# Will this change to a Trainium2 kernel pass its check?

The kernel runs 4 model parts in a row (deberta, fastc, griffin, zamba) on the 8 cores of one Trainium2 chip. It is written with Tile and Bass and kept as a source tree under src/, which a build step joins into one file. The check builds it, runs it in the instruction-level simulator with the race detector on, and compares the outputs with a reference. The source before the change passes.

## The change

~~~diff
--- a/src/deberta/project.py
+++ b/src/deberta/project.py
@@ -30,9 +30,10 @@
         for i in range(6):
             turn_x(g, i, turned, laid_a, laid_d)
         pack(g, nc.vector, K, packed_d)
-        vectors.turn(g, d.rows, d.cols, COLS, 6, (turned, 7), listed)
         for j in range(2):
             project(g, j, (packed, packed_d), laid_a, laid_d, projected)
+            if j == 0:
+                vectors.turn(g, d.rows, d.cols, COLS, 6, (turned, 7), listed)
             finish(g, j, listed, projected, queried, keyed)
         nc.vector.wait_ge(queried, 2)
         nc.vector.tensor_copy(d.qb[:], d.qt[:, bass.ds(g.c.pid % 2 * 384, 384)]).then_inc(queried, 1)
--- a/src/schedule.py
+++ b/src/schedule.py
@@ -113,41 +113,41 @@
 def zamba(g):
     r, z, sp = g.griffin, g.zamba, g.nc.sync
     g.nc.gpsimd.memset(z.raw[:, :, 0:3], 0.0)
-    with Exchange(g.tc, [z.h[:], z.all_sums[:], r.parts1[:]]) as x:
+    y2 = g.y_all[2][:, :, :].rearrange("(h q p) r d -> h p q r d", h=2, p=128)
+    y3 = [g.y_all[3][q * 128 : (q + 1) * 128, :, :] for q in range(2)]
+    store = lambda i, rows: sp.dma_start(out=g.outs[i][rows, :], in_=g.y_all[i][rows, :, :].rearrange("t r d -> t (r d)"))
+    with Exchange(g.tc, [z.h[:], z.all_sums[:], y2[0], r.parts1[:]]) as x:
         gr_mlp.wide(g, 1)
         tables.fetch(g, ACT.Softplus)
         gr_mlp.add_up(g, 0)
         x.gather(0, r.yt0[:], "R p t -> S p R t")
         za_enter.squares(g, r.yt0)
         x.gather(1, z.sums[:], "R p q -> S p R q")
+        x.gather(2, r.y0[:], "R p q d -> S p q R d")
         gr_mlp.narrow(g, 1)
-        x.scatter(2, r.part1[:], "R p S t -> S p R t")
-    y2 = g.y_all[2][:, :, :].rearrange("(h q p) r d -> h p q r d", h=2, p=128)
-    with Exchange(g.tc, [y2[0], y2[1]]) as x:
-        za_enter.run(g)
-        gr_mlp.add_up(g, 1)
-        for h, y in enumerate((r.y0, r.y1)):
-            x.gather(h, y[:], "R p q d -> S p q R d")
+        x.scatter(3, r.part1[:], "R p S t -> S p R t")
+    za_close.residual(g)
     stream.hold(g, 5)
     for i in range(2):
         sp.dma_start(out=g.outs[i][:, :], in_=g.y_all[i][:, :, :].rearrange("r p f -> (r p) f"))
+    store(2, slice(0, 256))
+    za_enter.run(g)
+    gr_mlp.add_up(g, 1)
     za_mix.run(g)
-    za_close.residual(g)
-    sp.dma_start(out=g.outs[2][:, :], in_=g.y_all[2][:, :, :].rearrange("t r d -> t (r d)"))
-    flat = lambda t: t[:]
-    with Exchange(g.tc, [z.all_sums2[:], z.outs0[:], z.outs1[:]]) as x:
+    with Exchange(g.tc, [z.all_sums2[:], z.outs0[:], z.outs1[:], y2[1]]) as x:
         for q, out in enumerate((z.out0, z.out1)):
             za_close.project(g, q)
             if q == 0:
                 za_close.squares(g)
                 x.gather(0, z.sums2[:], "R p q -> S p R q")
             x.scatter(1 + q, out[:], "R p S c -> S p R c")
+        x.gather(3, r.y1[:], "R p q d -> S p q R d")
     za_close.root(g)
-    y3 = [g.y_all[3][q * 128 : (q + 1) * 128, :, :] for q in range(2)]
     with Exchange(g.tc, y3) as x:
         for q, y in enumerate((z.y0, z.y1)):
             za_close.finish(g, q)
             x.gather(q, y[:], "R p c -> S p R c")
+    store(2, slice(256, 512))
     for q in range(2):
-        sp.dma_start(out=g.outs[3][q * 128 : (q + 1) * 128, :], in_=y3[q].rearrange("t r d -> t (r d)"))
+        store(3, slice(q * 128, (q + 1) * 128))
 
~~~

## Review

The diff moves vectors.turn in src/deberta/project.py behind the first project call and regroups the gathers of r.y0 and r.y1 in zamba of src/schedule.py. Which engines, queues and semaphores do the functions around the first hunk use, and what do turned, listed and packed_d count there?

~~~text
$ cat -n src/deberta/project.py | sed -n '1,80p'
1	import concourse.bass as bass
2	from concourse import mybir
3	from src.common import clock, vectors
4	from src.common.arena import BF16, P
5	from src.deberta.config import D, E, KC
6	from src.deberta.plan import B_K, B_Q, COLS
7	Q, K, V = range(3)
8	ACT, ALU = mybir.ActivationFunctionType, mybir.AluOpType
9	def run(g):
10	    nc, d, arena = g.nc, g.deberta, g.arena
11	    turned, projected = g.sem.pe[:2]
12	    laid_a, keyed = g.sem.act[:2]
13	    laid_d, queried, listed, packed_d = g.sem.dve[:4]
14	    packed = g.sem.pool[0]
15	    done = {
16	        (turned, 7): [d.x0[:], d.x1[:], d.x2[:], d.rows[:], g.c.eye[:]],
17	        (laid_a, 3): [d.xt[:], *arena.held(4)],
18	        (laid_d, 3): [d.xt[:], *arena.held(5)],
19	        (packed, 4): [d.w[:], d.w_qkv[:]],
20	        (packed_d, 2): [d.w[:], d.w_qkv[:]],
21	        (projected, 4): [d.xt[:], d.w[:], g.c.ones[:]],
22	        (listed, 1): [d.cols[:], *arena.held(6)],
23	        (queried, 3): [d.qt[:], d.qb[:], d.cols[:], *arena.held(0, 2)],
24	        (keyed, 4): [d.ka[:], d.kb[:], d.cols[:], *arena.held(1, 3)],
25	    }
26	    with g.tc.tile_critical(name="de_project", done=done):
27	        pack(g, nc.gpsimd, Q, packed)
28	        pack(g, nc.gpsimd, V, packed)
29	        clock.keep(g, 0, 12)
30	        for i in range(6):
31	            turn_x(g, i, turned, laid_a, laid_d)
32	        pack(g, nc.vector, K, packed_d)
33	        vectors.turn(g, d.rows, d.cols, COLS, 6, (turned, 7), listed)
34	        for j in range(2):
35	            project(g, j, (packed, packed_d), laid_a, laid_d, projected)
36	            finish(g, j, listed, projected, queried, keyed)
37	        nc.vector.wait_ge(queried, 2)
38	        nc.vector.tensor_copy(d.qb[:], d.qt[:, bass.ds(g.c.pid % 2 * 384, 384)]).then_inc(queried, 1)
39	def pack(g, engine, n, packed):
40	    d = g.deberta
41	    w = d.w_qkv[:, n * 1152 : (n + 1) * 1152].rearrange("p (k m) -> p k m", k=KC)
42	    engine.tensor_copy(d.w[:, n, :, 0:E], w[:, :, bass.ds(g.c.pid % 2 * P, E)]).then_inc(packed, 1)
43	    engine.tensor_copy(d.w[:, n, :, E:P], w[:, :, E:P]).then_inc(packed, 1)
44	def turn_x(g, i, turned, laid_a, laid_d):
45	    nc, d = g.nc, g.deberta
46	    bank = g.arena.bank(4 + i % 2, BF16)[:, 0:D].rearrange("p (k t) -> p k t", k=KC)
47	    laid, engine, copy = (laid_d, nc.vector, nc.vector.tensor_copy) if i % 2 else (laid_a, nc.scalar, nc.scalar.copy)
48	    if i >= 2:
49	        nc.tensor.wait_ge(laid, i // 2)
50	    for k in range(KC):
51	        last = nc.tensor.transpose(bank[:, k, :], (d.x0, d.x1, d.x2)[i // 2][:, i % 2, :].rearrange("p (f k) -> p k f", k=KC)[:, k, :], g.c.eye[:])
52	    last.then_inc(turned, 1)
53	    engine.wait_ge(turned, i + 1)
54	    copy(d.xt[:, :, i * P : (i + 1) * P], bank).then_inc(laid, 1)
55	def project(g, j, packed, laid_a, laid_d, projected):
56	    pe, d = g.nc.tensor, g.deberta
57	    pe.wait_ge(laid_a, 2 + j)
58	    pe.wait_ge(laid_d, 1 + 2 * j)
59	    for n in range(2):
60	        pe.wait_ge(packed[n], 2)
61	        for k in range(KC):
62	            last = pe.matmul(g.arena.bank(2 * j + n)[:, 0:384], lhsT=d.w[:, n, k, :], rhs=d.xt[:, k, j * 384 : j * 384 + 384], start=k == 0, stop=k == KC - 1)
63	        last.then_inc(projected, 1)
64	def finish(g, j, listed, projected, queried, keyed):
65	    nc, d, half = g.nc, g.deberta, slice(j * 384, j * 384 + 384)
66	    for engine in (nc.vector, nc.scalar):
67	        engine.wait_ge(listed, 1)
68	    nc.vector.wait_ge(projected, 2 * j + 1)
69	    nc.vector.tensor_scalar(d.qt[:, half], g.arena.bank(2 * j)[:, 0:384], d.cols[:, B_Q : B_Q + 1], 0.125, ALU.add, ALU.mult).then_inc(queried, 1)
70	    nc.scalar.wait_ge(projected, 2 * j + 2)
71	    for k, lanes in ((d.ka, slice(0, E)), (d.kb, slice(E, P))):
72	        nc.scalar.activation(k[lanes, half], g.arena.bank(2 * j + 1)[lanes, 0:384], ACT.Identity, bias=d.cols[lanes, B_K : B_K + 1]).then_inc(keyed, 1)
~~~

The lines show run using PE, Activation, DVE and Pool semaphores; turned reaches 6 in turn_x with its seventh increment not shown, packed_d reaches 2 in pack, and listed gates both engines in finish. Where are vectors.turn, called in the first hunk, and the residual, y0, y1, all_sums and gather named in the second hunk set?

~~~text
$ grep -rnE 'def turn\(|def residual|def gather|def scatter|class Exchange|\by0\b|\by1\b|all_sums|parts1|part1\b|y_all' src
src/griffin/mlp.py:31:    w, hid, part = stream.slot(g, W_DOWN), *((r.hid0, r.part0), (r.hid1, r.part1))[h]
src/griffin/mlp.py:67:    parts, yt, y = ((r.parts0, r.yt0, r.y0), (r.parts1, r.yt1, r.y1))[h]
src/griffin/rows.py:7:def residual(g):
src/griffin/rows.py:8:    y1 = g.y_all[1][:, :, :].rearrange("r p f -> (r p) f")
src/griffin/rows.py:9:    g.nc.sync.dma_start(out=g.griffin.x[:], in_=y1[bass.ds(g.c.pid * OWN, OWN), :])
src/griffin/plan.py:52:    "part1": (47392, [P, KD, 256], BF16),
src/griffin/plan.py:54:    "parts1": (55584, [P, 8, 256], BF16),
src/griffin/plan.py:57:    "y0": (42656, [P, 2, P], BF16),
src/griffin/plan.py:58:    "y1": (27648, [P, 2, P], BF16),
src/schedule.py:25:    g.y_all = [dram("y0_all", [8, OWN, 768]), dram("y1_all", [8, OWN, 512]), dram("y2_all", [512, 8, 128]), dram("y3_all", [256, 8, 256])]
src/schedule.py:64:    with Exchange(g.tc, [g.y_all[0][:, :, :]]) as x:
src/schedule.py:84:    with Exchange(g.tc, [*(r.us[at, :, :] for at in lanes), g.y_all[1][:, :, :]]) as x:
src/schedule.py:116:    with Exchange(g.tc, [z.h[:], z.all_sums[:], r.parts1[:]]) as x:
src/schedule.py:124:        x.scatter(2, r.part1[:], "R p S t -> S p R t")
src/schedule.py:125:    y2 = g.y_all[2][:, :, :].rearrange("(h q p) r d -> h p q r d", h=2, p=128)
src/schedule.py:129:        for h, y in enumerate((r.y0, r.y1)):
src/schedule.py:133:        sp.dma_start(out=g.outs[i][:, :], in_=g.y_all[i][:, :, :].rearrange("r p f -> (r p) f"))
src/schedule.py:136:    sp.dma_start(out=g.outs[2][:, :], in_=g.y_all[2][:, :, :].rearrange("t r d -> t (r d)"))
src/schedule.py:138:    with Exchange(g.tc, [z.all_sums2[:], z.outs0[:], z.outs1[:]]) as x:
src/schedule.py:146:    y3 = [g.y_all[3][q * 128 : (q + 1) * 128, :, :] for q in range(2)]
src/schedule.py:148:        for q, y in enumerate((z.y0, z.y1)):
src/common/vectors.py:3:def turn(g, rows, cols, count, bank, turned, listed):
src/common/exchange.py:2:class Exchange:
src/common/exchange.py:10:    def scatter(self, i, src, pattern, view=None):
src/common/exchange.py:12:    def gather(self, i, src, pattern, view=None):
src/common/softmax.py:22:def turn(g, n, p, diag, width, parts, scaled, turned):
src/fastc/project.py:79:def turn(g, n, bank, ready, turned):
src/zamba/close.py:7:def residual(g):
src/zamba/close.py:8:    y2 = g.y_all[2][0:T, :, :].rearrange("(q p) r d -> p q (r d)", p=128)
src/zamba/close.py:45:    done = {(added, 2): [z.all_sums2[:]], (rooted, 1): [z.root2[:], g.c.root[:]]}
src/zamba/close.py:47:        root_of(g, z.all_sums2[:], z.root2[:], V, EPS, added, rooted)
src/zamba/close.py:51:    outs, y = ((z.outs0, z.y0), (z.outs1, z.y1))[q]
src/zamba/plan.py:29:    "all_sums": (2080, [P, 8, 2], F32),
src/zamba/plan.py:46:    "y0": (26112, [P, COLS], BF16),
src/zamba/plan.py:47:    "y1": (26624, [P, COLS], BF16),
src/zamba/plan.py:49:    "all_sums2": (27168, [P, 8, 2], F32),
src/zamba/enter.py:40:        (added, 5): [z.all_sums[:], z.root[:], z.diag[:]],
src/zamba/enter.py:112:    root_of(g, z.all_sums[:], z.root[:], IN, EPS, added, rooted)
~~~

The list shows griffin y1 at offset 27648 and y0 at 42656, griffin part1 at 47392, zamba y0 at 26112 and all_sums2 at 27168, and vectors.turn in src/common/vectors.py line 3; its body is not shown yet. Since the gather of r.y1 now comes after za_mix.run and za_close.project, which zamba tiles and widths lie around 27648?

~~~text
$ cat -n src/zamba/plan.py | sed -n '1,75p'
1	import concourse.bass as bass
2	from src.common.arena import BF16, F32, P
3	from src.common.stream import rows
4	from src.zamba.config import BLOCKS, COLS, HEADS, K, T, TAPS, V
5	G_A, G_O, TAP = 0, 16, 20
6	U_COLS = 1024
7	NCOLS = TAP + TAPS * BLOCKS
8	W_Z, W_U, W_O = 25, 27, 29
9	NEXT = 31
10	CONSTS = {
11	    "rows": (0, [64, P], BF16),
12	    "cols": (256, [P, NCOLS], F32),
13	    "skip": (448, [P, HEADS], BF16),
14	    "head": (480, [HEADS, 2], BF16),
15	    "rate": (512, [HEADS, 2], F32),
16	    "raw_dt": (544, [P, 2 * K, HEADS], BF16),
17	    "w_dt": (672, [P, K, HEADS], BF16),
18	    "tri": (736, [P, P], F32),
19	    "ones": (1248, [P, P], F32),
20	    "sel": (1760, [HEADS, HEADS, P], F32),
21	    "one": (3808, [HEADS, T], F32),
22	    "taps": (4832, [P, BLOCKS, TAPS, P], BF16),
23	}
24	END = 10976
25	WORK = {
26	    "scale": (0, [P, T], F32),
27	    "sq": (1024, [P, T], F32),
28	    "sums": (2048, [P, 2], F32),
29	    "all_sums": (2080, [P, 8, 2], F32),
30	    "root": (2144, [P, 2], F32),
31	    "diag": (2176, [P, 2, P], F32),
32	    "dt": (3200, [HEADS, 2, T], F32),
33	    "step": (5248, [HEADS, T], F32),
34	    "by": (6272, [P, 2, 2, HEADS], F32),
35	    "link": (6336, [P, T + 128], F32),
36	    "fade": (7872, [P, HEADS, T + 128], F32),
37	    "w": (14016, [P, 2, T + 128], BF16),
38	    "v": (15552, [P, HEADS, 2, P], BF16),
39	    "m": (18944, [P, 2, T], F32),
40	    "sq2": (20992, [P, HEADS, T], BF16),
41	    "mg0": (23040, [P, T], BF16),
42	    "mg1": (23552, [P, T], BF16),
43	    "mg2": (24064, [P, T], BF16),
44	    "mg3": (24576, [P, T], BF16),
45	    "x": (25088, [P, 2, COLS], BF16),
46	    "y0": (26112, [P, COLS], BF16),
47	    "y1": (26624, [P, COLS], BF16),
48	    "sums2": (27136, [P, 2], F32),
49	    "all_sums2": (27168, [P, 8, 2], F32),
50	    "root2": (27232, [P, 2], F32),
51	    "h": (29184, [P, 8, T], BF16),
52	    "raw": (33280, [P, BLOCKS, 3 + T], BF16),
53	    "u": (36416, [P, BLOCKS, T], BF16),
54	    "gate": (39488, [P, HEADS, T], BF16),
55	    "out0": (43296, [P, 8, COLS], BF16),
56	    "out1": (47392, [P, 8, COLS], BF16),
57	    "outs0": (51488, [P, 8, COLS], BF16),
58	    "outs1": (55584, [P, 8, COLS], BF16),
59	}
60	def loads(ins, pid):
61	    w = lambda n: ins["zamba_w_" + n]
62	    out = {}
63	    for h in range(2):
64	        out[W_Z + h] = [(i * 4 * 512, rows(w("z"), i * K + 4 * h, i * K + 4 * h + 4)) for i in range(2)]
65	        out[W_U + h] = []
66	        for i in range(2):
67	            part = rows(w("u"), i * K + 4 * h, i * K + 4 * h + 4)
68	            first = i * 4 * U_COLS
69	            out[W_U + h] += [(first, part[:, :, bass.ds(pid * 512, 512)], 0, U_COLS), (first + 512, part[:, :, V:], 0, U_COLS)]
70	        out[W_O + h] = [(0, rows(w("o"), 2 * h, 2 * h + 2))]
71	    return out
~~~

The grep placed y0, y1, part1 and parts1 in src/griffin/plan.py, lines 52 to 58, with P and KD not yet printed. With the later reader of r.y1 in src/schedule.py, which other griffin tiles share the byte ranges of r.y0 and r.y1?

~~~text
$ cat -n src/griffin/plan.py | sed -n '1,75p'
1	from src.common.arena import BF16, F32, P
2	from src.common.stream import rows
3	from src.griffin.config import CHUNKS, D, IN, KD, KF, KI, OWN, SIDE_BY_SIDE, T, TAIL, TAPS
4	B_Y, B_U, B_R, B_I, RATE, TAP = 0, 1, 2, 3, 4, 5
5	TAIL_COLS, RATE0 = 9, 18
6	G_M = 19
7	NCOLS = 27
8	W_IN, W_GATE, W_O, W_MLP, W_DOWN = 19, 20, 21, 23, 24
9	CONSTS = {
10	    "rows": (0, [P, P], BF16),
11	    "cols": (256, [P, NCOLS], F32),
12	    "half": (384, [P, 2], F32),
13	    "decay": (416, [P, 3], F32),
14	    "gain": (448, [P, 2, KI], BF16),
15	    "flat": (480, [P, 2 * SIDE_BY_SIDE + D], BF16),
16	    "taps": (2944, [P, TAPS, P], BF16),
17	    "tail_taps": (3968, [SIDE_BY_SIDE, TAPS, TAIL], BF16),
18	    "w_in_tail": (4288, [P, KI, SIDE_BY_SIDE], BF16),
19	    "w_gate_tail": (5120, [P, CHUNKS, SIDE_BY_SIDE], BF16),
20	}
21	END = 7200
22	WORK = {
23	    "hs": (0, [104, IN], BF16),
24	    "own": (1024, [P, KI, 96], BF16),
25	    "ss": (1792, [104, 4], F32),
26	    "x": (1856, [OWN, IN], BF16),
27	    "mixr": (2880, [P, CHUNKS, OWN], BF16),
28	    "sq2": (4160, [OWN, 2, IN], F32),
29	    "xh": (8256, [OWN, 2, D], BF16),
30	    "ht": (12352, [P, KD, OWN], BF16),
31	    "xt": (13376, [P, KD, OWN], BF16),
32	    "h": (14848, [P, 8, KI * 96], BF16),
33	    "act": (14848, [P, 2, 256], BF16),
34	    "hid0": (15872, [P, KF, 256], BF16),
35	    "hid1": (17408, [P, KF, 256], BF16),
36	    "us": (20992, [P, CHUNKS, T], BF16),
37	    "hs2": (20992, [P, 8, KD * OWN], BF16),
38	    "side": (31232, [P, T], BF16),
39	    "tail_side": (32256, [SIDE_BY_SIDE, T], BF16),
40	    "u": (33280, [P, 3 + T], BF16),
41	    "tail_u": (34336, [SIDE_BY_SIDE, 3 + T], BF16),
42	    "uc": (35392, [P, T], BF16),
43	    "tail_uc": (36416, [SIDE_BY_SIDE, T], BF16),
44	    "mix": (37440, [P, T], BF16),
45	    "tail_mix": (38464, [SIDE_BY_SIDE, T], BF16),
46	    "th": (39488, [SIDE_BY_SIDE, 2, 256], F32),
47	    "xts": (41632, [P, 8, OWN], BF16),
48	    "keep": (43296, [P, 2, T], F32),
49	    "gate": (47392, [P, 2, T], F32),
50	    "feed": (51488, [P, 2, T], F32),
51	    "part0": (43296, [P, KD, 256], BF16),
52	    "part1": (47392, [P, KD, 256], BF16),
53	    "parts0": (51488, [P, 8, 256], BF16),
54	    "parts1": (55584, [P, 8, 256], BF16),
55	    "yt0": (59680, [P, 256], BF16),
56	    "yt1": (60192, [P, 256], BF16),
57	    "y0": (42656, [P, 2, P], BF16),
58	    "y1": (27648, [P, 2, P], BF16),
59	}
60	def loads(ins):
61	    w = lambda n: ins["griffin_w_" + n]
62	    out = {W_IN: [], W_GATE: []}
63	    for i, n in enumerate("yu"):
64	        halves = w(n)[:, :].rearrange("(h p k) n -> h p (k n)", h=2, p=P)
65	        out[W_IN] += [((2 * i + h) * KI * 160, halves[h]) for h in range(2)]
66	    for i, n in enumerate("ri"):
67	        out[W_GATE] += by_chunks(w(n), 160, 0, CHUNKS, i * CHUNKS * 160)
68	    for h in range(2):
69	        out[W_O + h] = by_chunks(w("o"), D, 5 * h, 5, 0)
70	    out[W_MLP] = [(i * 8 * 384, rows(w("m" + n), 0, 8)) for i, n in enumerate(("gate", "up"))]
71	    out[W_DOWN] = [(0, rows(w("mdown"), 0, KF))]
72	    return out
73	def by_chunks(matrix, n, first, count, at):
74	    m = matrix[:, :].rearrange("(c q k) n -> c q (k n)", c=8, k=CHUNKS)[:, :, first * n : (first + count) * n]
75	    return [(at, m[:, 0:12, :], 0), (at, m[:, 12:16, :], 96)]
~~~

The grep placed residual in src/zamba/close.py at line 7, reading g.y_all[2][0:T], while the changed schedule calls it before the gather of r.y1 into y2[1]. Which queue carries the read, and what do project, squares and finish in the file use?

~~~text
$ cat -n src/zamba/close.py | sed -n '1,70p'
1	from concourse import bass, mybir
2	from src.common import stream
3	from src.zamba.config import COLS, D, EPS, HEADS, T, V
4	from src.zamba.enter import root_of
5	from src.zamba.plan import W_O
6	ACT, ALU = mybir.ActivationFunctionType, mybir.AluOpType
7	def residual(g):
8	    y2 = g.y_all[2][0:T, :, :].rearrange("(q p) r d -> p q (r d)", p=128)
9	    g.nc.sync.dma_start(out=g.zamba.x[:], in_=y2[:, :, bass.ds(g.c.pid % 4 * COLS, COLS)])
10	def squares(g):
11	    nc, z, bank = g.nc, g.zamba, g.arena.bank(4)[:, 0:2]
12	    summed, filed = g.sem.pe[0], g.sem.dve[0]
13	    done = {(summed, 1): [z.sq2[:], g.c.ones[:]], (filed, 1): [z.sums2[:], *g.arena.held(4)]}
14	    with g.tc.tile_critical(name="za_squares2", done=done):
15	        for q in range(2):
16	            for h in range(HEADS):
17	                last = nc.tensor.matmul(bank[:, q : q + 1], lhsT=z.sq2[:, h, q * 128 : (q + 1) * 128], rhs=g.c.ones[:, 0:1], start=h == 0, stop=h == HEADS - 1)
18	        last.then_inc(summed, 1)
19	        nc.vector.wait_ge(summed, 1)
20	        nc.vector.tensor_copy(z.sums2[:], bank).then_inc(filed, 1)
21	def project(g, q):
22	    nc, z = g.nc, g.zamba
23	    summed, moved, kept = g.sem.pe[0], g.sem.act[0], g.sem.dve[0]
24	    out, banks = ((z.out0, (0, 1, 2, 3)), (z.out1, (5, 6, 7, 4)))[q]
25	    w, mg = [stream.slot(g, W_O + i) for i in range(2)], (z.mg0, z.mg1, z.mg2, z.mg3)
26	    done = {
27	        (summed, 4): [*(t[:] for t in mg), *(s[:] for s in w)],
28	        (moved, 2): [out[:], *g.arena.held(banks[0], banks[2])],
29	        (kept, 2): [out[:], *g.arena.held(banks[1], banks[3])],
30	    }
31	    with g.tc.tile_critical(name=f"za_out{q}", done=done):
32	        for h in range(HEADS):
33	            for n in range(4):
34	                at = h % 2 * D + n * 512
35	                last = nc.tensor.matmul(g.arena.bank(banks[n]), lhsT=mg[h][:, q * 128 : (q + 1) * 128], rhs=w[h // 2][:, at : at + 512], start=h == 0, stop=h == HEADS - 1)
36	                if h == HEADS - 1:
37	                    last.then_inc(summed, 1)
38	        for n in range(4):
39	            engine, copy, sem = (nc.vector, nc.vector.tensor_copy, kept) if n % 2 else (nc.scalar, nc.scalar.copy, moved)
40	            engine.wait_ge(summed, n + 1)
41	            copy(out[:, 2 * n : 2 * n + 2, :], g.arena.bank(banks[n]).rearrange("p (s c) -> p s c", s=2)).then_inc(sem, 1)
42	def root(g):
43	    z = g.zamba
44	    added, rooted = g.sem.dve[0], g.sem.pool[0]
45	    done = {(added, 2): [z.all_sums2[:]], (rooted, 1): [z.root2[:], g.c.root[:]]}
46	    with g.tc.tile_critical(name="za_root2", done=done):
47	        root_of(g, z.all_sums2[:], z.root2[:], V, EPS, added, rooted)
48	def finish(g, q):
49	    nc, z = g.nc, g.zamba
50	    summed, closed = g.sem.pe[0], g.sem.dve[0]
51	    outs, y = ((z.outs0, z.y0), (z.outs1, z.y1))[q]
52	    total = g.arena.bank(2 * q)[:, 0:COLS]
53	    done = {(summed, 1): [outs[:], g.c.eye[:]], (closed, 1): [y[:], z.x[:], z.root2[:], *g.arena.held(2 * q)]}
54	    with g.tc.tile_critical(name=f"za_finish{q}", done=done):
55	        for c in range(8):
56	            last = nc.tensor.matmul(total, lhsT=g.c.eye[:], rhs=outs[:, c, :], start=c == 0, stop=c == 7)
57	        last.then_inc(summed, 1)
58	        nc.vector.wait_ge(summed, 1)
59	        nc.vector.scalar_tensor_tensor(y[:], total, z.root2[:, q : q + 1], z.x[:, q, :], ALU.mult, ALU.add).then_inc(closed, 1)
~~~

The grep showed the Exchange class in src/common/exchange.py at line 2 with scatter at line 10 and gather at line 12; the bodies were not shown. The changed blocks give an Exchange four destinations each and issue indices 2 and 3: what semaphore does each index use?

~~~text
$ cat -n src/common/exchange.py | sed -n '1,60p'
1	GROUP = [list(range(8))]
2	class Exchange:
3	    def __init__(self, tc, outs):
4	        self.outs, self.context = outs, tc.collective(replica_groups=GROUP, shared_outs=list(outs), sems=len(outs))
5	    def __enter__(self):
6	        self.cc = self.context.__enter__()
7	        return self
8	    def __exit__(self, *error):
9	        return self.context.__exit__(*error)
10	    def scatter(self, i, src, pattern, view=None):
11	        self._send(i, src, view, rearrange=pattern)
12	    def gather(self, i, src, pattern, view=None):
13	        self._send(i, src, view, repeat=pattern)
14	    def _send(self, i, src, view, **pattern):
15	        out = self.outs[i] if view is None else view
16	        inc = self.cc.remote_dma_broadcast_einops(out, src, remote_sem=self.cc.sems[i], **pattern)
17	        self.cc.wait_inc(self.cc.sems[i], inc, acquire=[self.outs[i]])
~~~

The diff showed the zamba function in src/schedule.py from line 113 on, with stream.hold between the exchanges, but not the whole order of calls that precede it. What runs before the two changed exchange blocks?

~~~text
$ cat -n src/schedule.py | sed -n '1,80p'
1	from concourse import mybir
2	from src.common import stream, tables
3	from src.common.arena import BF16, WORK, recut
4	from src.common.consts import Consts
5	from src.common.exchange import Exchange
6	from src.deberta import attend as de_attend, ffn as de_ffn, load as de_load, mix as de_mix, plan as de_plan, project as de_project
7	from src.deberta.config import HALO, OWN, ROWS
8	from src.fastc import attend as fc_attend, close as fc_close, conv as fc_conv, half as fc_half, load as fc_load, plan as fc_plan, project as fc_project
9	from src.griffin import enter as gr_enter, load as gr_load, mlp as gr_mlp, plan as gr_plan, recur as gr_recur, rows as gr_rows
10	from src.griffin.config import CHUNKS, MAIN, TAIL_AT
11	from src.zamba import close as za_close, enter as za_enter, load as za_load, mix as za_mix, plan as za_plan
12	ACT = mybir.ActivationFunctionType
13	def place(g):
14	    g.loads = de_plan.loads(g.ins) | fc_plan.loads(g.ins) | gr_plan.loads(g.ins)
15	    shift = lambda plan, by: {n: (at + by, *rest) for n, (at, *rest) in plan.items()}
16	    fc_at = max(de_plan.END, za_plan.END)
17	    gr_at = fc_at + fc_plan.END
18	    work = gr_at + gr_plan.END
19	    lay = lambda name, consts, at, plan: g.arena.lay(name, shift(consts, at) | shift(plan, work), WORK)
20	    g.deberta = lay("de", de_plan.CONSTS, 0, de_plan.WORK)
21	    g.fastc = lay("fc", fc_plan.CONSTS, fc_at, fc_plan.WORK)
22	    g.griffin = lay("gr", gr_plan.CONSTS, gr_at, gr_plan.WORK)
23	    g.zamba = lay("za", za_plan.CONSTS, 0, za_plan.WORK)
24	    dram = lambda name, shape: g.nc.dram_tensor(name, shape, BF16)
25	    g.y_all = [dram("y0_all", [8, OWN, 768]), dram("y1_all", [8, OWN, 512]), dram("y2_all", [512, 8, 128]), dram("y3_all", [256, 8, 256])]
26	def run(g):
27	    place(g)
28	    de_load.first(g)
29	    g.c = Consts(g.nc, g.arena)
30	    g.loads |= za_plan.loads(g.ins, g.c.pid)
31	    de_load.slots(g)
32	    de_load.run(g)
33	    fc_load.clear(g)
34	    gr_load.clear(g)
35	    fc_load.run(g)
36	    gr_load.run(g)
37	    deberta(g)
38	    fastc(g)
39	    griffin(g)
40	    zamba(g)
41	def deberta(g):
42	    d = g.deberta
43	    de_project.run(g)
44	    with Exchange(g.tc, [d.mixr[:]]) as x:
45	        de_attend.run(g)
46	        x.scatter(0, recut(d.mixt[:, 0:ROWS], [d.mixt[:].ap[0], [OWN, 8], [1, ROWS]]), "R p S a -> S p R a")
47	    tables.fetch(g, ACT.Gelu_apprx_tanh)
48	    de_mix.run(g)
49	    stream.feed(g, 5, 11, 1)
50	    fc_load.prepare(g)
51	    de_ffn.run(g)
52	    stream.feed(g, 12, 14)
53	    tables.fetch(g, ACT.Silu)
54	def fastc(g):
55	    d, f = g.deberta, g.fastc
56	    fc_half.run(g, 1)
57	    tables.fetch(g, ACT.Exp)
58	    za_load.run(g)
59	    with Exchange(g.tc, [f.kts[:], f.vs[0:OWN, :, :]]) as x:
60	        fc_project.keys(g)
61	        x.gather(0, f.own[:].rearrange("p k t -> p (k t)"), "R p f -> S p R f")
62	        x.gather(1, f.v[HALO : HALO + OWN, :], "R p f -> S p R f")
63	    fc_project.queries(g)
64	    with Exchange(g.tc, [g.y_all[0][:, :, :]]) as x:
65	        fc_attend.run(g)
66	        x.gather(0, d.y[HALO : HALO + OWN, :], "R p f -> S R p f")
67	    stream.feed(g, 15, 23, 2)
68	    tables.fetch(g, ACT.Sigmoid)
69	    fc_conv.run(g)
70	    stream.feed(g, 24, 25)
71	    fc_half.run(g, 2)
72	    stream.feed(g, 26, 26)
73	def griffin(g):
74	    f, r, sp = g.fastc, g.griffin, g.nc.sync
75	    for t in (r.u, r.tail_u):
76	        g.nc.gpsimd.memset(t[:, 0:3], 0.0)
77	    with Exchange(g.tc, [r.h[:]]) as x:
78	        fc_close.run(g)
79	        gr_enter.scale(g)
80	        x.gather(0, r.own[:].rearrange("p k t -> p (k t)"), "R p f -> S p R f")
~~~

The lines so far show that zamba tiles end at 27240 after root2 and resume at h, 29184, so griffin y1 at 27648 meets none; x at 25088 lies in the hs2 slot; residual reads only rows 0 to T on sync; each Exchange index has its own semaphore. The schedule's first 80 lines do not show the changed blocks. Where are hs2, hid, act, z.x and hold read or written?

~~~text
$ grep -rnE '\bhs2\b|z\.x\b|zamba\.x\b|r\.y[01]\b|\bhid[01]\b|def hold|def feed|def slot|hold\(|y2|tile_release|\.act\b|collective\(|raw_dt|r\.us\b' src
src/griffin/recur.py:11:    bent, raised, rooted = g.sem.act[:3]
src/griffin/recur.py:15:        (made, 6): [r.us[:], w[:], r.w_gate_tail[:], r.flat[:], g.c.ones[:], *arena.held(7)],
src/griffin/recur.py:41:            last = pe.matmul(out, lhsT=weights, rhs=r.us[:, k, cols(h)], start=k == 0, stop=i < 2 and k == CHUNKS - 1)
src/griffin/mlp.py:9:    made, bent, met = g.sem.pe[0], g.sem.act[0], g.sem.dve[0]
src/griffin/mlp.py:10:    w, hid = stream.slot(g, W_MLP), (r.hid0, r.hid1)[h]
src/griffin/mlp.py:12:        (made, 2 * KF): [r.hs2[:], w[:], *([g.c.ones[:], *arena.held(4)] if h == 0 else [])],
src/griffin/mlp.py:14:        (met, KF): [hid[:], r.act[:], *arena.held(0, 2)],
src/griffin/mlp.py:24:            nc.scalar.activation(r.act[:, f % 2, :], arena.bank(f % 2 * 2)[:, 0:HALF], ACT.Gelu_apprx_tanh).then_inc(bent, 1)
src/griffin/mlp.py:27:            nc.vector.tensor_tensor(hid[:, f, :], r.act[:, f % 2, :], arena.bank(f % 2 * 2 + 1)[:, 0:HALF], ALU.mult).then_inc(met, 1)
src/griffin/mlp.py:30:    summed, moved, kept = g.sem.pe[1], g.sem.act[1], g.sem.dve[1]
src/griffin/mlp.py:31:    w, hid, part = stream.slot(g, W_DOWN), *((r.hid0, r.part0), (r.hid1, r.part1))[h]
src/griffin/mlp.py:58:            last = pe.matmul(out, lhsT=w[:, at : at + 128], rhs=r.hs2[:, 4 * h : 4 * h + 4, k * OWN : (k + 1) * OWN], start=k == 0, stop=k == KD - 1)
src/griffin/mlp.py:65:    filed, written = g.sem.act[:2]
src/griffin/mlp.py:67:    parts, yt, y = ((r.parts0, r.yt0, r.y0), (r.parts1, r.yt1, r.y1))[h]
src/griffin/rows.py:13:    squared, halved, copied, filed = g.sem.act[:4]
src/griffin/plan.py:34:    "hid0": (15872, [P, KF, 256], BF16),
src/griffin/plan.py:35:    "hid1": (17408, [P, KF, 256], BF16),
src/griffin/plan.py:37:    "hs2": (20992, [P, 8, KD * OWN], BF16),
src/griffin/enter.py:11:    turned, (squared, filed), shrunk, rooted = g.sem.pe[0], g.sem.act[:2], g.sem.dve[0], g.sem.pool[0]
src/griffin/enter.py:37:    filed, sided = g.sem.act[:2]
src/griffin/load.py:31:    softened = g.sem.act[0]
src/deberta/project.py:12:    laid_a, keyed = g.sem.act[:2]
src/deberta/ffn.py:11:    lit = g.sem.act[0]
src/deberta/attend.py:11:    raised, moved, stored, filed = g.sem.act[:4]
src/deberta/load.py:31:def slots(g):
src/schedule.py:25:    g.y_all = [dram("y0_all", [8, OWN, 768]), dram("y1_all", [8, OWN, 512]), dram("y2_all", [512, 8, 128]), dram("y3_all", [256, 8, 256])]
src/schedule.py:84:    with Exchange(g.tc, [*(r.us[at, :, :] for at in lanes), g.y_all[1][:, :, :]]) as x:
src/schedule.py:87:            view = r.us[lanes[i], :, :].rearrange_multi_partition("(r q) k t -> r q k t", r=8)
src/schedule.py:102:    with Exchange(g.tc, [r.hs2[:], r.xts[:]]) as x:
src/schedule.py:125:    y2 = g.y_all[2][:, :, :].rearrange("(h q p) r d -> h p q r d", h=2, p=128)
src/schedule.py:126:    with Exchange(g.tc, [y2[0], y2[1]]) as x:
src/schedule.py:129:        for h, y in enumerate((r.y0, r.y1)):
src/schedule.py:131:    stream.hold(g, 5)
src/common/stream.py:21:def slot(g, n):
src/common/stream.py:23:def feed(g, first, last, calm=0):
src/common/stream.py:28:def hold(g, calm):
src/common/exchange.py:4:        self.outs, self.context = outs, tc.collective(replica_groups=GROUP, shared_outs=list(outs), sems=len(outs))
src/fastc/project.py:12:    filed = g.sem.act[0]
src/fastc/project.py:35:    filed = g.sem.act[0]
src/fastc/conv.py:12:    opened = g.sem.act[0]
(58 lines in all)
~~~

The earlier list showed vectors.turn at line 3 of src/common/vectors.py, called in the first hunk with bank 6 and (turned, 7). Its body is still open: which engine waits on which count, and does a wait there look for something that project now puts ahead on PE?

~~~text
$ cat -n src/common/vectors.py | sed -n '1,30p'
1	from concourse import mybir
2	MULT = mybir.AluOpType.mult
3	def turn(g, rows, cols, count, bank, turned, listed):
4	    sem, value = turned
5	    out = g.arena.bank(bank, rows.dtype)[:, 0:count]
6	    g.nc.tensor.transpose(out, rows[0:count, :], g.c.eye[0:count, 0:count]).then_inc(sem, 1)
7	    g.nc.vector.wait_ge(sem, value)
8	    g.nc.vector.tensor_copy(cols[:, 0:count], out).then_inc(listed, 1)
~~~

vectors.turn transposes on PE into bank 6 and has DVE wait for turned at 7, then DVE adds to listed; project adds nothing to turned. The hazards are that x and y1 lie in hs2's range, the queue order, the early residual, and outs1 over parts1. The grep, cut at 40 of 58 lines, showed hs2 in a done entry at mlp.py line 12 and read at line 58. Is line 58 reached after residual?

~~~text
$ cat -n src/griffin/mlp.py | sed -n '7,84p'
7	def wide(g, h):
8	    nc, r, arena = g.nc, g.griffin, g.arena
9	    made, bent, met = g.sem.pe[0], g.sem.act[0], g.sem.dve[0]
10	    w, hid = stream.slot(g, W_MLP), (r.hid0, r.hid1)[h]
11	    done = {
12	        (made, 2 * KF): [r.hs2[:], w[:], *([g.c.ones[:], *arena.held(4)] if h == 0 else [])],
13	        (bent, KF): [],
14	        (met, KF): [hid[:], r.act[:], *arena.held(0, 2)],
15	    }
16	    with g.tc.tile_critical(name=f"gr_wide{h}", done=done):
17	        if h == 0:
18	            clock.keep(g, 4, 28)
19	        for f in range(KF):
20	            widen(g, h, f, made, met)
21	            nc.scalar.wait_ge(made, 2 * f + 1)
22	            if f >= 2:
23	                nc.scalar.wait_ge(met, f - 1)
24	            nc.scalar.activation(r.act[:, f % 2, :], arena.bank(f % 2 * 2)[:, 0:HALF], ACT.Gelu_apprx_tanh).then_inc(bent, 1)
25	            nc.vector.wait_ge(made, 2 * f + 2)
26	            nc.vector.wait_ge(bent, f + 1)
27	            nc.vector.tensor_tensor(hid[:, f, :], r.act[:, f % 2, :], arena.bank(f % 2 * 2 + 1)[:, 0:HALF], ALU.mult).then_inc(met, 1)
28	def narrow(g, h):
29	    nc, r, arena = g.nc, g.griffin, g.arena
30	    summed, moved, kept = g.sem.pe[1], g.sem.act[1], g.sem.dve[1]
31	    w, hid, part = stream.slot(g, W_DOWN), *((r.hid0, r.part0), (r.hid1, r.part1))[h]
32	    done = {
33	        (summed, KD): [hid[:], w[:]],
34	        (moved, KD // 2): [part[:], *arena.held(4, 6)],
35	        (kept, KD // 2): [part[:], *arena.held(5, 7)],
36	    }
37	    with g.tc.tile_critical(name=f"gr_narrow{h}", done=done):
38	        for j in range(KD):
39	            out = arena.bank(4 + j % 4)[:, 0:HALF]
40	            engine, copy, sem = (nc.vector, nc.vector.tensor_copy, kept) if j % 2 else (nc.scalar, nc.scalar.copy, moved)
41	            if j >= 4:
42	                nc.tensor.wait_ge(sem, (j - 4) // 2 + 1)
43	            for f in range(KF):
44	                last = nc.tensor.matmul(out, lhsT=w[:, f * D + j * 128 : f * D + j * 128 + 128], rhs=hid[:, f, :], start=f == 0, stop=f == KF - 1)
45	                if h == 1 and j == f == 0:
46	                    stream.free(g, W_MLP, last)
47	            last.then_inc(summed, 1)
48	            engine.wait_ge(summed, j + 1)
49	            copy(part[:, j, :], out).then_inc(sem, 1)
50	def widen(g, h, f, made, met):
51	    pe, r, w = g.nc.tensor, g.griffin, stream.slot(g, W_MLP)
52	    if f >= 2:
53	        pe.wait_ge(met, f - 1)
54	    for i in range(2):
55	        out = g.arena.bank(f % 2 * 2 + i)[:, 0:HALF]
56	        for k in range(KD):
57	            at = (i * KD + k) * 384 + f * 128
58	            last = pe.matmul(out, lhsT=w[:, at : at + 128], rhs=r.hs2[:, 4 * h : 4 * h + 4, k * OWN : (k + 1) * OWN], start=k == 0, stop=k == KD - 1)
59	            if h == f == i == k == 0:
60	                stream.arrived(g, last)
61	        last.then_inc(made, 1)
62	def add_up(g, h):
63	    nc, r, arena = g.nc, g.griffin, g.arena
64	    summed, turned = g.sem.pe[:2]
65	    filed, written = g.sem.act[:2]
66	    total, bank = arena.bank(0)[:, 0:HALF], arena.bank(2, BF16)[:, 0:HALF].rearrange("p (q d) -> p q d", q=2)
67	    parts, yt, y = ((r.parts0, r.yt0, r.y0), (r.parts1, r.yt1, r.y1))[h]
68	    done = {
69	        (summed, 1): [parts[:], r.xts[:]],
70	        (filed, 1): [yt[:], *arena.held(0)],
71	        (turned, 1): [yt[:], g.c.eye[:]],
72	        (written, 1): [y[:], *arena.held(2)],
73	    }
74	    with g.tc.tile_critical(name=f"gr_sum{h}", done=done):
75	        first = nc.tensor.matmul(total, lhsT=g.c.eye[:], rhs=r.xts[:, 4 * h : 4 * h + 4, :], start=True, stop=False)
76	        if h == 1:
77	            stream.free(g, W_DOWN, first)
78	        for c in range(8):
79	            last = nc.tensor.matmul(total, lhsT=g.c.eye[:], rhs=parts[:, c, :], start=False, stop=c == 7)
80	        last.then_inc(summed, 1)
81	        nc.scalar.wait_ge(summed, 1)
82	        nc.scalar.copy(yt[:], total).then_inc(filed, 1)
83	        nc.tensor.wait_ge(filed, 1)
84	        for q in range(2):
~~~

The earlier grep placed hold at line 28 and slot at line 21 of src/common/stream.py, and the diff moves za_enter.run and add_up(g, 1) from before stream.hold(g, 5) to after it. Which queue does hold use, does it wait for anything, and does it touch the slots that za_enter or za_close read?

~~~text
$ cat -n src/common/stream.py | sed -n '1,50p'
1	from types import SimpleNamespace
2	from src.common.arena import BF16, P, WEIGHTS, recut
3	UNIT = 2048
4	TURNS = 8
5	PLACES = (
6	    (0, 2, ()), (2, 3, ()), (5, 3, ()), (8, 3, ()), (11, 3, ()), (14, 3, ()),
7	    (17, 3, ()), (20, 3, ()), (23, 2, ()), (25, 2, ()), (0, 2, (0,)), (2, 2, (1,)),
8	    (4, 3, (1, 2)), (7, 3, (2, 3)), (10, 1, (3,)), (11, 2, (4,)), (13, 2, (4, 5)), (15, 2, (5,)),
9	    (17, 2, (6,)), (19, 2, (6, 7)), (21, 2, (7,)), (23, 3, (8, 9)), (0, 3, (10, 11)), (3, 3, (11, 12)),
10	    (6, 2, (12, 13)), (8, 2, (13,)), (10, 2, (14, 15)), (12, 4, (15, 16, 17)), (16, 4, (17, 18, 19)), (20, 2, (19, 20)),
11	    (22, 2, (20, 21)),
12	)
13	def ring(nc, tc, arena):
14	    put = lambda n, first, units: arena.put(f"load{n}", [P, units * UNIT], BF16, WEIGHTS[0] + first * UNIT * 2)
15	    return SimpleNamespace(
16	        slots=[put(n, first, units) for n, (first, units, _) in enumerate(PLACES)],
17	        landed=[tc.alloc_semaphore(f"landed{i}") for i in range(TURNS)],
18	        freed=[tc.alloc_semaphore(f"freed{i}") for i in range(TURNS)],
19	        calm=tc.alloc_semaphore("calm"),
20	    )
21	def slot(g, n):
22	    return g.ring.slots[n]
23	def feed(g, first, last, calm=0):
24	    for n in range(first, last + 1):
25	        load(g, n, g.loads[n], calm)
26	def free(g, n, reader):
27	    reader.then_inc(g.ring.freed[n % TURNS], 1)
28	def hold(g, calm):
29	    sem = g.sem.small[0]
30	    with g.tc.tile_critical(name=f"hold{calm}", done={(sem, 1): []}):
31	        g.nc.sync.wait_ge(g.ring.calm, calm)
32	        g.nc.sync.sem_inc(sem, 1)
33	def arrived(g, first):
34	    first.then_inc(g.ring.calm, 1)
35	def load(g, n, pieces, calm):
36	    sp, tensor = g.nc.sync, slot(g, n)
37	    landed = g.ring.landed[n % TURNS]
38	    with g.tc.tile_critical(name=f"load{n}", done={(landed, 16 * len(pieces)): [tensor[:]]}):
39	        if calm:
40	            sp.wait_ge(g.ring.calm, calm)
41	        for m in PLACES[n][2]:
42	            sp.wait_ge(g.ring.freed[m % TURNS], m // TURNS + 1)
43	        for first, view, *rest in pieces:
44	            lane, step = (*rest, 0)[:2] if rest else (0, view.shape[-1])
45	            lanes, runs = view.shape[0], [[step, view.shape[1]]] if len(view.shape) == 3 else []
46	            if runs and not step:
47	                lanes, runs = lanes * view.shape[1], []
48	            out = tensor[lane : lane + lanes, first : first + 1]
49	            sp.dma_start(out=recut(out, [out.ap[0], *runs, [1, view.shape[-1]]]), in_=view).then_inc(landed, 16)
50	def rows(w, lo, hi):
~~~

src/common/exchange.py showed that each Exchange opens tc.collective with shared_outs and that each send ends in wait_inc with acquire on its own destination. What do the pages in docs say about when a destination counts as free on the other cores?

~~~text
$ grep -rnE 'shared_outs|collective\(|wait_inc|acquire=|remote_dma_broadcast' docs
(library or docs, not printed)
~~~

mlp.py line 58 is inside widen, which wide calls before residual. hold waits on sync for calm at 5 and touches no slot. Still open is where the fifth calm increment lies, since line 60 shows just one. Does the changed kernel pass?

## Verdict

1. The change puts vectors.turn behind project 0, sends y0 in zamba's first exchange and y1 in its second, and issues residual before za_enter.
2. deberta: project (lines 57-63) waits for laid_a, laid_d, packed and packed_d, which earlier code raises, and adds nothing to turned. turn still makes increment 7 and uses bank 6, while project 0 uses banks 0 and 1. finish waits for listed at line 67. Closed.
3. y1 must live longer: 27648 + 2*128*2 = 28160. zamba root2 ends at 27232 + 2*4 = 27240 and h starts at 29184. Closed within that plan.
4. x is 25088 to 26112, inside hs2's range. hs2 is read at mlp.py line 58 inside widen, traced before residual, and wide lists hs2 in done at line 12. Closed, if Tile orders overlapping ranges as it likely does.
5. residual reads rows 0 to T. x has two blocks of 128 rows, so these are the 256 rows of y2[0], acquired by exchange.py line 17. Closed.
6. outs1 shares 55584 with parts1; add_up(1) lists parts1 in done (line 69) and is traced before the exchange that shares outs1. Likely closed.
7. Weightiest risk, open: za_enter may wait at entry for stores behind hold(5). If za_enter itself made the fifth calm increment, this could deadlock. Likely passes.

Forecast: passes.

## The check

~~~text
tile_stack_deberta_fastc_griffin_zamba.py: 42 modules, 2265 lines
Relative error of output 0 in the simulator: 3.128e-03
Relative error of output 1 in the simulator: 4.645e-03
Relative error of output 2 in the simulator: 7.458e-03
Relative error of output 3 in the simulator: 8.663e-03
1 passed
~~~

## What the pass rests on

The check passed, with all four outputs within 8.7e-03 relative error; a pass does not show whether the fifth calm increment comes before hold(5) or which tile choice matters. Where does src call stream.arrived and hold, the point left open, and which code writes zamba's mg tiles, which lie below griffin y1 at 27648?

~~~text
$ grep -rnE 'arrived\(|hold\(g|\bmg[0-3]\b' src
src/griffin/recur.py:45:                stream.arrived(g, last)
src/griffin/mlp.py:60:                stream.arrived(g, last)
src/deberta/mix.py:40:                stream.arrived(g, last)
src/schedule.py:130:    stream.hold(g, 5)
src/common/stream.py:28:def hold(g, calm):
src/common/stream.py:33:def arrived(g, first):
src/fastc/attend.py:53:            stream.arrived(g, last)
src/zamba/mix.py:17:        (gained, 1): [z.mg0[:]],
src/zamba/mix.py:18:        (gained, 2): [z.mg1[:]],
src/zamba/mix.py:19:        (gained, 3): [z.mg2[:]],
src/zamba/mix.py:20:        (gained, HEADS): [z.mg3[:], z.m[:], z.cols[:]],
src/zamba/mix.py:51:    out = (z.mg0, z.mg1, z.mg2, z.mg3)[h]
src/zamba/close.py:25:    w, mg = [stream.slot(g, W_O + i) for i in range(2)], (z.mg0, z.mg1, z.mg2, z.mg3)
src/zamba/plan.py:41:    "mg0": (23040, [P, T], BF16),
src/zamba/plan.py:42:    "mg1": (23552, [P, T], BF16),
src/zamba/plan.py:43:    "mg2": (24064, [P, T], BF16),
src/zamba/plan.py:44:    "mg3": (24576, [P, T], BF16),
src/zamba/enter.py:97:            stream.arrived(g, last)
~~~

The list shows five calls of arrived, in recur.py, mlp.py, mix.py of deberta, attend.py and zamba enter.py line 97, so the fifth may come from za_enter, which now follows hold(5); mg is written in src/zamba/mix.py. In what part of za_enter does line 97 stand, and how is that section opened?

~~~text
$ cat -n src/zamba/enter.py | sed -n '28,106p'
28	    nc, z, arena = g.nc, g.zamba, g.arena
29	    made, swept, spreads, timed, linked, turned = g.sem.pe[:6]
30	    curved, softened, faded = g.sem.act[:3]
31	    added, scaled, stepped, masked, gapped, valued = g.sem.dve[:6]
32	    rooted = g.sem.pool[0]
33	    slots = [stream.slot(g, n) for n in (W_U, W_U + 1, W_Z, W_Z + 1)]
34	    done = {
35	        (made, 1 + BLOCKS + HEADS): [z.h[:], z.w_dt[:], *(s[:] for s in slots)],
36	        (swept, BLOCKS): [z.raw[:], z.taps[:]],
37	        (spreads, 3): [z.ones[:], g.c.ones[:], z.sel[:], z.dt[:]],
38	        (curved, BLOCKS + 1): [z.u[:], z.gate[:]],
39	        (softened, 1): [z.rate[:]],
40	        (added, 5): [z.all_sums[:], z.root[:], z.diag[:]],
41	        (rooted, 1): [g.c.root[:]],
42	        (scaled, 1 + BLOCKS + HEADS): [z.scale[:], z.gate[:], *arena.held(0)],
43	        (timed, 1): [g.c.eye32[:]],
44	        (stepped, 3): [z.step[:], z.one[:]],
45	        (linked, 1): [],
46	        (masked, 3): [z.link[:], z.tri[:], *arena.held(2)],
47	        (gapped, 2 * HEADS): arena.held(6, 7),
48	        (faded, HEADS): [z.fade[:]],
49	        (turned, HEADS): [g.c.eye[:]],
50	        (valued, 2 * HEADS): [z.v[:], z.by[:], *arena.held(4, 5)],
51	    }
52	    with g.tc.tile_critical(name="za_in", done=done):
53	        clock.keep(g, 7, 8)
54	        for n in range(4):
55	            make(g, n, slots, made, scaled)
56	        scales(g, added, rooted, spreads)
57	        take(g, 0, made, scaled)
58	        nc.scalar.wait_ge(scaled, 1)
59	        nc.scalar.activation(z.dt[:, 0, :], z.dt[:, 0, :], ACT.Softplus, bias=z.rate[:, 0:1]).then_inc(softened, 1)
60	        for n in range(1, 1 + BLOCKS + HEADS):
61	            take(g, n, made, scaled)
62	            if n <= BLOCKS:
63	                sweep(g, n - 1, swept, scaled, curved)
64	            if n + 3 <= BLOCKS + HEADS:
65	                make(g, n + 3, slots, made, scaled)
66	            if n == 3:
67	                steps(g, softened, stepped, timed)
68	            if n == 4:
69	                links.links(g, curved, linked, masked)
70	            if n == 5:
71	                by_position(g, timed, stepped)
72	                links.spread(g, stepped, spreads)
73	            if 5 <= n < 5 + HEADS:
74	                links.gaps(g, n - 5, spreads, gapped)
75	            if n > BLOCKS:
76	                links.values(g, n - 1 - BLOCKS, curved, turned, valued)
77	                links.fade(g, n - 1 - BLOCKS, gapped, faded)
78	        nc.scalar.wait_ge(scaled, 1 + BLOCKS + HEADS)
79	        nc.scalar.activation(z.gate[:], z.gate[:], ACT.Silu).then_inc(curved, 1)
80	def bank_of(g, n):
81	    return g.arena.bank((n - 1) % 3)[:, 0:T] if n else g.arena.bank(3)[0:HEADS, 0:T]
82	def make(g, n, slots, made, scaled):
83	    pe, z = g.nc.tensor, g.zamba
84	    if n >= 4:
85	        pe.wait_ge(scaled, n - 2)
86	    for k in range(K):
87	        if n == 0:
88	            w = z.w_dt[:, k, :]
89	        elif n <= BLOCKS:
90	            at = k % 4 * U_COLS + ORDER[n - 1] * 128
91	            w = slots[k // 4][:, at : at + 128]
92	        else:
93	            at = k % 4 * 512 + (n - 1 - BLOCKS) * 128
94	            w = slots[2 + k // 4][:, at : at + 128]
95	        last = pe.matmul(bank_of(g, n), lhsT=w, rhs=z.h[:, k, :], start=k == 0, stop=k == K - 1)
96	        if n == k == 0:
97	            stream.arrived(g, last)
98	    last.then_inc(made, 1)
99	def take(g, n, made, scaled):
100	    dve, z = g.nc.vector, g.zamba
101	    scale = z.scale[:] if n else z.scale[0:HEADS, :]
102	    if n == 0:
103	        out = z.dt[:, 0, :]
104	    elif n <= BLOCKS:
105	        out = z.raw[:, ORDER[n - 1], 3:]
106	    else:
~~~

The list shows mg0 to mg3 in the done entries of src/zamba/mix.py and chosen at line 51. Which engine writes them there, and does the section name any other tile, so that a griffin y1 laid over an mg tile would be overwritten before its gather?

~~~text
$ cat -n src/zamba/mix.py | sed -n '8,66p'
8	    squared, gained = g.sem.act[:2]
9	    weighed, skipped = g.sem.dve[:2]
10	    gated = g.sem.pool[0]
11	    done = {
12	        (weighed, HEADS): [z.fade[:], z.link[:]],
13	        (mixed, HEADS): [z.v[:], z.w[:]],
14	        (skipped, HEADS): [z.u[:], z.skip[:], *arena.held(6, 7)],
15	        (gated, HEADS): [z.gate[:]],
16	        (squared, HEADS): [z.sq2[:]],
17	        (gained, 1): [z.mg0[:]],
18	        (gained, 2): [z.mg1[:]],
19	        (gained, 3): [z.mg2[:]],
20	        (gained, HEADS): [z.mg3[:], z.m[:], z.cols[:]],
21	    }
22	    with g.tc.tile_critical(name="za_mix", done=done):
23	        for s in range(HEADS + 1):
24	            if s < HEADS:
25	                weigh(g, s, mixed, weighed)
26	                mix(g, s, weighed, skipped, mixed)
27	            if s:
28	                finish(g, s - 1, mixed, skipped, gated, squared, gained)
29	def weigh(g, h, mixed, weighed):
30	    dve, z = g.nc.vector, g.zamba
31	    if h >= 2:
32	        dve.wait_ge(mixed, h - 1)
33	    dve.tensor_tensor(z.w[:, h % 2, :], z.fade[:, h, :], z.link[:], ALU.mult).then_inc(weighed, 1)
34	def mix(g, h, weighed, skipped, mixed):
35	    pe, z = g.nc.tensor, g.zamba
36	    bank = g.arena.bank(6 + h % 2)[:, 0:T]
37	    pe.wait_ge(weighed, h + 1)
38	    if h >= 2:
39	        pe.wait_ge(skipped, h - 1)
40	    pe.matmul(bank, lhsT=z.v[:, h, 0, :], rhs=z.w[:, h % 2, 0:T], start=True, stop=False)
41	    pe.matmul(bank[:, 128:], lhsT=z.v[:, h, 1, :], rhs=z.w[:, h % 2, T:], start=False, stop=True).then_inc(mixed, 1)
42	def finish(g, h, mixed, skipped, gated, squared, gained):
43	    nc, z, m = g.nc, g.zamba, g.zamba.m[:, h % 2, :]
44	    nc.vector.wait_ge(mixed, h + 1)
45	    if h >= 2:
46	        nc.vector.wait_ge(squared, h - 1)
47	    nc.vector.scalar_tensor_tensor(m, z.u[:, h, :], z.skip[:, h : h + 1], g.arena.bank(6 + h % 2)[:, 0:T], ALU.mult, ALU.add).then_inc(skipped, 1)
48	    nc.gpsimd.wait_ge(skipped, h + 1)
49	    nc.gpsimd.tensor_tensor(m, m, z.gate[:, h, :], ALU.mult).then_inc(gated, 1)
50	    nc.scalar.wait_ge(gated, h + 1)
51	    out = (z.mg0, z.mg1, z.mg2, z.mg3)[h]
52	    nc.scalar.activation(out[:], m, ACT.Copy, scale=z.cols[:, G_O + h : G_O + h + 1]).then_inc(gained, 1)
53	    nc.scalar.activation(z.sq2[:, h, :], m, ACT.Square).then_inc(squared, 1)
~~~

Line 97 is in the za_in section's first make; za_mix writes mg2 with the scalar engine at line 52 and names no griffin y1. The counts of the arrived loops in recur.py, mix.py of deberta and attend.py were not shown, so the fifth increment stays unplaced. How does src/common/arena.py make tiles, so that two tiles over the same bytes would either wait for a slot or overwrite each other?

~~~text
$ cat -n src/common/arena.py | sed -n '1,60p'
1	from types import SimpleNamespace
2	from concourse import bass, mybir
3	BF16 = mybir.dt.bfloat16
4	F32 = mybir.dt.float32
5	SIZE = {BF16: 2, F32: 4}
6	P = 128
7	CONSTS = (16512, 16512 + 5632)
8	WEIGHTS = (CONSTS[1], CONSTS[1] + 9 * 12288)
9	WORK = (WEIGHTS[1], 229344)
10	class Arena:
11	    def __init__(self, nc):
12	        self.nc, self.at, self.first, self.placed = nc, {}, {}, {}
13	        self.slab = nc.alloc_sbuf_tensor("slab", [P, (WORK[1] - CONSTS[0]) // 4], F32)
14	        self.pairs = [nc.alloc_psum_tensor(f"pair{i}", [P, 1024], F32) for i in range(2)]
15	        self.singles = [nc.alloc_psum_tensor(f"bank{i}", [P, 512], F32) for i in range(4, 8)]
16	    def place(self, region, name, shape, dtype=BF16):
17	        at = self.at.setdefault(region, region[0])
18	        self.at[region] = at + -(-nbytes(shape, dtype) // 32) * 32
19	        self.first[name] = at
20	        assert self.at[region] <= region[1], f"{name}: region ends at {region[1]}, needs {self.at[region]}"
21	        return self.put(name, shape, dtype, at)
22	    def put(self, name, shape, dtype, at):
23	        tensor = self.nc.alloc_sbuf_tensor_at(name, list(shape), dtype, offset=at)
24	        self.placed[tensor.name] = tensor
25	        return tensor
26	    def over(self, old, name, shape, dtype=BF16):
27	        return self.nc.alloc_sbuf_tensor_at(name, list(shape), dtype, offset=self.first[old])
28	    def restart(self, region, at=None):
29	        self.at[region] = region[0] if at is None else at
30	    def lay(self, layer, plan, region):
31	        out = SimpleNamespace()
32	        for name, (at, shape, dtype) in plan.items():
33	            assert at % 32 == 0 and region[0] + at + nbytes(shape, dtype) <= region[1], f"{layer} {name}: {at} + {nbytes(shape, dtype)}"
34	            setattr(out, name, self.put(f"{layer}_{name}", shape, dtype, region[0] + at))
35	        return out
36	    def bank(self, i, dtype=F32):
37	        ap = self.pairs[i // 2][:, i % 2 * 512 : i % 2 * 512 + 512] if i < 4 else self.singles[i - 4][:]
38	        return ap if dtype == F32 else ap.bitcast(dtype)
39	    def pair(self, i, width):
40	        return self.pairs[i][:].rearrange("p (b n) -> p b n", b=2)[:, :, 0:width]
41	    def whole(self, ap):
42	        return self.placed[ap.tensor.name][:]
43	    def held(self, *banks):
44	        return [self.pairs[b // 2][:] if b < 4 else self.singles[b - 4][:] for b in banks]
45	def nbytes(shape, dtype):
46	    size = SIZE[dtype]
47	    for n in shape[1:]:
48	        size *= n
49	    return size
50	def recut(view, steps):
51	    return bass.AP(view.tensor, view.offset, steps)
~~~

Arena.lay in src/common/arena.py puts each name as a tensor at a fixed offset and checks just alignment and the region's end, so overlap is refused by neither. The question is the choice of bytes for griffin y1, whose gather now follows za_mix. What does the check report when y1 has exactly the bytes of zamba mg2, 24064 to 24576?

Griffin y1 at 27648 to 28160 lies in the gap between zamba root2, which ends at 27240, and h, which starts at 29184. The change gathers y1 after za_mix, so in this gap y1 stays whole that long. Moved to 24064, y1 has the bytes of mg2: add_up(1) writes y1, za_mix then writes mg2 through line 52 of src/zamba/mix.py, and the gather reads y1 afterwards. The simulator's read check should find bytes last written through mg2; with that check silent, output 2 would be wrong in rows 256 to 511.

~~~diff
--- a/src/griffin/plan.py
+++ b/src/griffin/plan.py
@@ -55,7 +55,7 @@
     "yt0": (59680, [P, 256], BF16),
     "yt1": (60192, [P, 256], BF16),
     "y0": (42656, [P, 2, P], BF16),
-    "y1": (27648, [P, 2, P], BF16),
+    "y1": (24064, [P, 2, P], BF16),
 }
 def loads(ins):
     w = lambda n: ins["griffin_w_" + n]
~~~

A bad read is likely: the build should succeed, and the simulator should stop at the gather of gr_y1, potentially conflicting with za_mg2, which wrote those bytes last. No race and no deadlock is expected.

~~~text
tile_stack_deberta_fastc_griffin_zamba.py: 42 modules, 2265 lines
E   concourse.bass_interp.WorkerFailure: Worker process crashed during simulation: 1 (exit code 1), 3 (exit code 1), 5 (exit code 1), 6 (exit code 1), 8 (exit code 1)
E   Worker 1 raised RuntimeError: Attempt to read data for sbuf tensor timed_kernel/gr_y1_232 (id: 143) accessed memory that's potentially conflicting with
E     - timed_kernel/za_mg2_262 (debug: Some(OpDebugInfo(OpDebugInfoData { op_name: None, tensorizer_id: None, filename: Some("tile_stack_deberta_fastc_griffin_zamba.py"), lineno: Some(26), bass_funcname: Some("common_arena__Arena.put"), kernel_name: Some("test_tile_stack_deberta_fastc_griffin_zamba:timed_kernel"), 
E    [len(self.mem_ids) = 199]
E   caused by RuntimeError: in instruction I-3917: OpDebugInfo(OpDebugInfoData { op_name: None, tensorizer_id: None, filename: Some("tile_stack_deberta_fastc_griffin_zamba.py"), lineno: Some(126), bass_funcname: Some("common_exchange__Exchange._send"), kernel_name: Some("test_tile_stack_deberta_fastc_griffin_zamba:timed_kernel"), 
E   (The other workers' errors are in this exception's `raised`, and on stderr.)
1 failed
~~~

## Why

The gather of griffin y1 in src/schedule.py now follows za_mix, so y1 has to keep its bytes longer. In src/griffin/plan.py it takes 27648 to 28160; in src/zamba/plan.py root2 ends at 27240 and h starts at 29184, so no zamba work tile lies on those bytes. With y1 moved to 24064, the bytes of mg2, the read in _send stopped as potentially conflicting with za_mg2.

The runs isolate neither the later vectors.turn nor the earlier residual. The passing run shows no deadlock at hold(5), but the printed lines do not settle which call makes the fifth calm increment.

In these runs, y1's gather held where no other tile was written over its bytes between add_up(1) and that gather, and failed where mg2 was.

Read before the verdict: src/deberta/project.py:1-80, src/zamba/plan.py:1-75, src/griffin/plan.py:1-75, src/zamba/close.py:1-70, src/common/exchange.py:1-60, src/schedule.py:1-80, src/common/vectors.py:1-30, src/griffin/mlp.py:7-84, src/common/stream.py:1-50.
